# Will this change to a Trainium2 kernel pass its check?

The kernel runs 3 model parts in a row (glmedge, zamba, falcon3) on the 8 cores of one Trainium2 chip. It is written with Tile and Bass and kept as a source tree under src/, which a build step joins into one file. The check builds it, runs it in the instruction-level simulator with the race detector on, and compares the outputs with a reference. The source before the change passes.

## The change

~~~diff
--- a/src/common/sems.py
+++ b/src/common/sems.py
@@ -1,7 +1,7 @@
 from types import SimpleNamespace
 from src.common import exchange, stream
 NAMES = """
-    const_dve const_pool early angles small steps vec_pe vec_dve x0 x1 x2
+    const_dve const_pool early angles small steps wk wv vec_pe vec_dve x0 x1 x2
     prep_pe prep_dve tab_dve tab_pe tab_act own_act own_pool stat_act norm_act norm_pe bc_act
     qkv_pe qkv_act qkv_dve perm_pe v_act
     att_pe att_max att_act att_dve att_tp att_pt att_pv att_mix
--- a/src/falcon3/plan.py
+++ b/src/falcon3/plan.py
@@ -12,5 +12,5 @@
     ("part", "weights", S5 + 3264, [128, 256], BF16), ("fsum", "keys", 4096, [128, 2, 512], F32), ("fy", "keys", 8192, [128, 16, 2, 16], BF16),
 ]
 K, V, Q, WK, WV, O = (8, 9), (3, 2), (10, 0), 11, 1, (8, 9)
-FULL_K, FULL_V, FULL_Q, FULL_WK, FULL_WV, FULL_O = (32, 64), (96, 96), (64, 96), 32, 96, (64, 96)
+FULL_K, FULL_V, FULL_Q, FULL_WK, FULL_WV, FULL_O = (32, 64), (96, 96), (64, 64), 32, 96, (64, 96)
 
--- a/src/glmedge/loads.py
+++ b/src/glmedge/loads.py
@@ -1,12 +1,16 @@
 from src.common import exchange, stream
-from src.glmedge import plan
+from src.glmedge import plan, prep
 def _w(k, name):
     return k.ins["glmedge_" + name]
 def first(k):
     to = stream.view(k, plan.WKV, 2, 16, 128)
-    kv = (plan.WKV, None, [(to[:, i], _w(k, n).rearrange("(p k) c -> p k c", k=16)) for i, n in enumerate(("w_k", "w_v"))])
+    kv = [(to[:, i], _w(k, n).rearrange("(p k) c -> p k c", k=16)) for i, n in enumerate(("w_k", "w_v"))]
+    k.sp.dma_start(out=kv[0][0], in_=kv[0][1]).then_inc(k.s.wk, 16)
     to, of = stream.view(k, plan.WQ, 16, 256), _w(k, "w_q").rearrange("(p k) c -> p k c", k=16)
-    return [kv, (plan.WQ, None, [(to[:, a:a + 8, :], of[:, a:a + 8, :]) for a in (0, 8)])]
+    stream.emit(k, [(plan.WQ, None, [(to[:, a:a + 8, :], of[:, a:a + 8, :]) for a in (0, 8)])])
+    prep.fetch(k, 1)
+    k.sp.dma_start(out=kv[1][0], in_=kv[1][1]).then_inc(k.s.wv, 16)
+    prep.fetch(k, 2)
 def _columns(k, first, half, free=(None, None)):
     to, out = stream.area(k, first, 3, 2, 16, 384), []
     for i, name in enumerate(("w_gate", "w_up")):
--- a/src/glmedge/plan.py
+++ b/src/glmedge/plan.py
@@ -13,5 +13,5 @@
     ("sq", "scratch", 11776, [128, 2, 2, 128], BF16),
 ]
 WKV, WQ, WO, WGU, WD = 0, 1, 2, (3, 6), (9, 10, 0)
-FULL_WD = (32, 32, 64)
+FULL_WD = (32, 32, 32)
 
--- a/src/glmedge/prep.py
+++ b/src/glmedge/prep.py
@@ -13,14 +13,14 @@
     k.dve.wait_ge(s.angles, 32)
     for to, of in ((t.cosd, t.cosn), (t.sind, t.sinn)):
         k.dve.tensor_copy(to[:, :, 0:64].rearrange("p b (i two) -> p b i two", two=2), of[:].unsqueeze(3).to_broadcast([128, 3, 32, 2])).then_inc(s.tab_dve, 1)
-def transpose(k, b):
+def transpose(k, b, span=range(4)):
     t, s = k.t, k.s
     chunks = t.x[:, b, :].rearrange("p (q k) -> p q k", k=16)
     if b == 0:
         k.pe.wait_ge(s.const_dve, consts.IDENT)
         k.dve.wait_ge(s.tab_dve, 1)
     k.pe.wait_ge((s.x0, s.x1, s.x2)[b], 16)
-    for g in range(4):
+    for g in span:
         n, half = 4 * b + g, k.bank[g % 2][:].bitcast(BF16)
         if n >= 2:
             k.pe.wait_ge(s.prep_dve, n - 1)
@@ -37,11 +37,12 @@
     k.act.wait_ge(k.s.stat_act, b + 1)
     k.act.wait_ge(k.s.const_dve, consts.IDENT)
     norm.root(k, slice(b, b + 1), 2048, k.t.eps6, 2 * b)
-def scale_tables(k):
+def scale_tables(k, b):
     k.dve.wait_ge(k.s.tab_act, 2)
-    k.dve.wait_ge(k.s.bc_act, 3)
+    k.dve.wait_ge(k.s.bc_act, b + 1)
     for table in (k.t.cosT, k.t.sinT):
-        k.dve.tensor_tensor(out=table[:], in0=table[:], in1=k.t.bc[:, 0:3, :].rearrange("p b t -> p (b t)"), op=OP.mult).then_inc(k.s.tab_dve, 1)
+        part = table[:, b * 128:(b + 1) * 128]
+        k.dve.tensor_tensor(out=part, in0=part, in1=k.t.bc[:, b, :], op=OP.mult).then_inc(k.s.tab_dve, 1)
 def warm(k, n):
     k.pe.wait_ge(k.s.const_dve, 1)
     for _ in range(n):
@@ -59,6 +60,7 @@
 def own(k):
     t, s, half = k.t, k.s, k.bank[5][:].bitcast(BF16)
     k.pe.wait_ge(s.small, vectors.SMALL)
+    k.pe.wait_ge(s.bc_act, 3)
     for m in range(2):
         for b in range(3):
             k.pe.transpose(half[:, m * 384 + b * 128:m * 384 + (b + 1) * 128], t.xown[:, b, m * 128:(m + 1) * 128], t.ident[:])
--- a/src/glmedge/qkv.py
+++ b/src/glmedge/qkv.py
@@ -7,7 +7,7 @@
     x, out = t.xg[:, :, b * 128:(b + 1) * 128], ps[:, i * 128:(i + 1) * 128]
     if i == 0:
         if b == 0:
-            k.pe.wait_ge(s.full[plan.WKV], 32)
+            k.pe.wait_ge(s.wk, 16)
         elif b == 2:
             k.pe.wait_ge(s.v_act, 1)
         k.pe.wait_ge(s.prep_dve, 4 * b + 4)
@@ -17,6 +17,8 @@
         w = kv[:, 0] if i == 0 else q[:, :, i * 128 - 128:i * 128]
         matmul.run(k, out, [(w[:, c, :], x[:, c, :]) for c in range(16)])
         return
+    if b == 0:
+        k.pe.wait_ge(s.wv, 16)
     matmul.run(k, out, [(x[:, c, :], kv[:, 1, c, :]) for c in range(16)]).then_inc(s.qkv_pe, 1)
     k.act.wait_ge(s.qkv_pe, b + 1)
     if b == 2:
@@ -32,7 +34,7 @@
     k.pe.wait_ge(s.qkv_dve, 3 * b)
     k.pe.matmul(ps[:, 0:384], t.perm[:], t.raw[:, b % 2].rearrange("p i t -> p (i t)"), start=True, stop=True).then_inc(s.perm_pe, 1)
     k.dve.wait_ge(s.qkv_act, b + 1)
-    k.dve.wait_ge(s.tab_dve, 5)
+    k.dve.wait_ge(s.tab_dve, 5 + 2 * b)
     k.dve.wait_ge(s.qkv_dve, 3 * b)
     k.dve.tensor_tensor(out=t.ra[:], in0=t.raw[:, b % 2], in1=table(t.cosT), op=OP.mult).then_inc(s.qkv_dve, 1)
     k.dve.wait_ge(s.perm_pe, b + 1)
--- a/src/schedule.py
+++ b/src/schedule.py
@@ -12,40 +12,47 @@
 FRONT, REAR = (0, 1), (2, 3)
 def start(k):
     vectors.gain(k)
-    for b in range(3):
-        prep.fetch(k, b)
+    prep.fetch(k, 0)
     vectors.angles(k)
-    stream.emit(k, loads.first(k))
+    loads.first(k)
     vectors.load(k)
     for layer_loads in (loads.early, vectors.steps, loads.late, zloads.early, floads.keys, zloads.last, floads.loads, floads.last):
         stream.emit(k, layer_loads(k))
     k.act.preload_act_table_set(norm.TABLE)
     consts.emit(k)
     prep.gain(k)
+def rotary(k, b):
+    norm.spread(k, b, 5, 2 * b + 2)
+    prep.scale_tables(k, b)
+    qkv.rotate(k, b)
 def glmedge(k):
     prep.warm(k, 24)
-    for b in range(3):
-        prep.transpose(k, b)
-        prep.statistics(k, b)
+    prep.transpose(k, 0)
+    prep.statistics(k, 0)
+    prep.warm(k, 16)
+    qkv.project(k, 0, 0)
     prep.double(k)
     prep.turn_tables(k)
-    norm.spread(k, 0, 5, 6, 3)
-    prep.scale_tables(k)
-    prep.warm(k, 40)
-    for i in range(4):
-        qkv.project(k, 0, i)
+    qkv.project(k, 0, 1)
+    qkv.project(k, 0, 2)
+    prep.transpose(k, 1)
+    qkv.project(k, 0, 3)
     qkv.values(k, 0)
+    prep.statistics(k, 1)
     qkv.project(k, 1, 0)
-    qkv.rotate(k, 0)
+    rotary(k, 0)
+    prep.transpose(k, 2, FRONT)
     qkv.project(k, 1, 1)
+    prep.transpose(k, 2, REAR)
     qkv.project(k, 1, 2)
     attention.scores(k, 0)
     attention.exponents(k, 0)
     attention.divide(k, 0)
     qkv.project(k, 1, 3)
     qkv.values(k, 1)
+    prep.statistics(k, 2)
     qkv.project(k, 2, 0)
-    qkv.rotate(k, 1)
+    rotary(k, 1)
     attention.transpose(k, 0)
     qkv.project(k, 2, 1)
     attention.mix(k, 0)
@@ -56,7 +63,7 @@
     qkv.project(k, 2, 3)
     qkv.values(k, 2)
     attention.transpose(k, 1)
-    qkv.rotate(k, 2)
+    rotary(k, 2)
     attention.mix(k, 1)
     prep.own(k)
     attention.scores(k, 2)
~~~

## Review

The diff replaces one call norm.spread(k, 0, 5, 6, 3) with a per-block rotary and splits prep.scale_tables. The first question is what src/glmedge/prep.py holds for fetch, transpose, statistics, scale_tables, double, turn_tables and own, and which semaphore counts each of them waits on.

~~~text
$ cat -n src/glmedge/prep.py | sed -n '1,80p'
1	from src.common import consts, norm, vectors
2	from src.common.types import AF, BF16, OP
3	from src.glmedge import plan
4	def fetch(k, b):
5	    sem = (k.s.x0, k.s.x1, k.s.x2)[b]
6	    k.sp.dma_start(out=k.t.x[:, b, :], in_=k.ins["glmedge_x"][b * 128:(b + 1) * 128, :]).then_inc(sem, 16)
7	def gain(k):
8	    t, s = k.t, k.s
9	    k.dve.wait_ge(s.early, 16)
10	    k.dve.tensor_copy(t.gainf[:], t.gain[:]).then_inc(s.tab_dve, 1)
11	def double(k):
12	    t, s = k.t, k.s
13	    k.dve.wait_ge(s.angles, 32)
14	    for to, of in ((t.cosd, t.cosn), (t.sind, t.sinn)):
15	        k.dve.tensor_copy(to[:, :, 0:64].rearrange("p b (i two) -> p b i two", two=2), of[:].unsqueeze(3).to_broadcast([128, 3, 32, 2])).then_inc(s.tab_dve, 1)
16	def transpose(k, b):
17	    t, s = k.t, k.s
18	    chunks = t.x[:, b, :].rearrange("p (q k) -> p q k", k=16)
19	    if b == 0:
20	        k.pe.wait_ge(s.const_dve, consts.IDENT)
21	        k.dve.wait_ge(s.tab_dve, 1)
22	    k.pe.wait_ge((s.x0, s.x1, s.x2)[b], 16)
23	    for g in range(4):
24	        n, half = 4 * b + g, k.bank[g % 2][:].bitcast(BF16)
25	        if n >= 2:
26	            k.pe.wait_ge(s.prep_dve, n - 1)
27	        for i in range(4):
28	            last = k.pe.transpose(half[:, i * 128:(i + 1) * 128], chunks[:, :, 4 * g + i], t.ident[:])
29	        last.then_inc(s.prep_pe, 1)
30	        k.dve.wait_ge(s.prep_pe, n + 1)
31	        k.dve.tensor_tensor(out=t.xg[:, 4 * g:4 * g + 4, b * 128:(b + 1) * 128], in0=half[:, 0:512].rearrange("p (i t) -> p i t", i=4),
32	                            in1=t.gainf[:, 4 * g:4 * g + 4].unsqueeze(2).to_broadcast([128, 4, 128]), op=OP.mult).then_inc(s.prep_dve, 1)
33	def statistics(k, b):
34	    k.act.wait_ge((k.s.x0, k.s.x1, k.s.x2)[b], 16)
35	    k.act.wait_ge(k.s.stat_act, b)
36	    k.act.activation(k.t.junk[:], k.t.x[:, b, :], AF.Square, accum_out=k.t.ss[:, b:b + 1]).then_inc(k.s.stat_act, 1)
37	    k.act.wait_ge(k.s.stat_act, b + 1)
38	    k.act.wait_ge(k.s.const_dve, consts.IDENT)
39	    norm.root(k, slice(b, b + 1), 2048, k.t.eps6, 2 * b)
40	def scale_tables(k):
41	    k.dve.wait_ge(k.s.tab_act, 2)
42	    k.dve.wait_ge(k.s.bc_act, 3)
43	    for table in (k.t.cosT, k.t.sinT):
44	        k.dve.tensor_tensor(out=table[:], in0=table[:], in1=k.t.bc[:, 0:3, :].rearrange("p b t -> p (b t)"), op=OP.mult).then_inc(k.s.tab_dve, 1)
45	def warm(k, n):
46	    k.pe.wait_ge(k.s.const_dve, 1)
47	    for _ in range(n):
48	        k.pe.matmul(k.bank[7][:, 0:128], k.t.ones[:], k.t.ones[:], start=True, stop=True)
49	def turn_tables(k):
50	    t, s = k.t, k.s
51	    k.pe.wait_ge(s.tab_dve, 3)
52	    for i, (bank, of, to) in enumerate(((4, t.cosd, t.cosT), (6, t.sind, t.sinT))):
53	        half = k.bank[bank][:].bitcast(BF16)
54	        for b in range(3):
55	            last = k.pe.transpose(half[:, b * 128:(b + 1) * 128], of[:, b, :], t.ident[:])
56	        last.then_inc(s.tab_pe, 1)
57	        k.act.wait_ge(s.tab_pe, i + 1)
58	        k.act.copy(to[:], half[:, 0:384]).then_inc(s.tab_act, 1)
59	def own(k):
60	    t, s, half = k.t, k.s, k.bank[5][:].bitcast(BF16)
61	    k.pe.wait_ge(s.small, vectors.SMALL)
62	    for m in range(2):
63	        for b in range(3):
64	            k.pe.transpose(half[:, m * 384 + b * 128:m * 384 + (b + 1) * 128], t.xown[:, b, m * 128:(m + 1) * 128], t.ident[:])
65	    vectors.turn(k, half[:, 768:800])
66	    k.act.wait_ge(s.vec_pe, 1)
67	    k.act.copy(t.vec[:], half[:, 768:800]).then_inc(s.own_act, 1)
68	    k.act.copy(t.xT[:], half[:, 0:768].rearrange("p (m t) -> p m t", m=2)).then_inc(s.own_act, 1)
69	    k.pool.wait_ge(s.own_act, 2)
70	    for m in range(2):
71	        k.pool.tensor_scalar(out=t.xTg[:, m, :], in0=t.xT[:, m, :], scalar1=t.vec[:, vectors.GM + m:vectors.GM + m + 1], scalar2=None, op0=OP.mult).then_inc(s.own_pool, 1)
~~~

In prep.py transpose uses banks 0 and 1, turn_tables banks 4 and 6, warm bank 7, own bank 5; scale_tables waited for bc_act 3. Named in the diff, norm.spread gets bank 5, 2 * b + 2 in place of 6 and no longer the trailing 3. What do spread and norm.root in src/common/norm.py wait on and write?

~~~text
$ cat -n src/common/norm.py | sed -n '1,60p'
1	from src.common.types import AF, F32
2	TABLE = "natural_log_exp_and_others"
3	PLAN = [
4	    ("ss", "state", 13824, [128, 12], F32), ("rs", "state", 13888, [128, 12], F32), ("eight", "state", 13952, [128, 8], F32),
5	    ("bc", "state", 9216, [128, 6, 128], F32),
6	]
7	def gathered(k, n, parts, width, eps):
8	    k.act.wait_ge(k.s.norm_act, 3 * n - 3)
9	    k.act.activation(k.t.eight[:], parts, AF.Copy, accum_out=k.t.ss[:, n:n + 1]).then_inc(k.s.norm_act, 1)
10	    root(k, slice(n, n + 1), width, eps, 3 * n - 2)
11	def root(k, cols, width, eps, before):
12	    t, s = k.t, k.s
13	    k.act.wait_ge(s.norm_act, before)
14	    k.act.activation(t.rs[:, cols], t.ss[:, cols], AF.Ln, bias=eps[:], scale=1.0 / width).then_inc(s.norm_act, 1)
15	    k.act.wait_ge(s.norm_act, before + 1)
16	    k.act.activation(t.rs[:, cols], t.rs[:, cols], AF.Exp, scale=-0.5).then_inc(s.norm_act, 1)
17	def spread(k, n, bank, ready, count=1, first=0):
18	    t, s, ps = k.t, k.s, k.bank[bank][:, first:first + 128 * count]
19	    k.pe.wait_ge(s.norm_act, ready)
20	    k.pe.wait_ge(s.bc_act, n)
21	    for i in range(count):
22	        last = k.pe.matmul(ps[:, i * 128:(i + 1) * 128], t.rs[:, n + i:n + i + 1].to_broadcast([128, 128]), t.identf[:], start=True, stop=True)
23	    last.then_inc(s.norm_pe, count)
24	    k.act.wait_ge(s.norm_pe, n + count)
25	    k.act.copy(t.bc[:, n % 6:n % 6 + count, :], ps.rearrange("p (i t) -> p i t", i=count)).then_inc(s.bc_act, count)
26	def partial(k, squares, out, last=True):
27	    blocks = squares.shape[1]
28	    for m in range(blocks):
29	        ins = k.pe.matmul(out, squares[:, m, :], k.t.ones[:, 0:1], start=m == 0, stop=m == blocks - 1)
30	    if last:
31	        ins.then_inc(k.s.ss_pe, 1)
32	def attach(k, count, ps, message):
33	    k.dve.wait_ge(k.s.ss_pe, count)
34	    k.dve.tensor_copy(message.bitcast(F32), ps).then_inc(k.s.ss_dve, 1)
~~~

In norm.py spread waits norm_act ready and bc_act n on k.pe, writes PSUM of the given bank, and lines 24-25 copy it to t.bc on k.act and raise bc_act by count. The diff also moves qkv.project. Which banks, tiles and counts does src/glmedge/qkv.py use around these calls?

~~~text
$ cat -n src/glmedge/qkv.py | sed -n '1,60p'
1	from src.common import consts, matmul, stream
2	from src.common.types import AF, OP
3	from src.glmedge import plan
4	def project(k, b, i):
5	    t, s, ps = k.t, k.s, k.bank[2 + b % 2]
6	    kv, q = stream.view(k, plan.WKV, 2, 16, 128), stream.view(k, plan.WQ, 16, 256)
7	    x, out = t.xg[:, :, b * 128:(b + 1) * 128], ps[:, i * 128:(i + 1) * 128]
8	    if i == 0:
9	        if b == 0:
10	            k.pe.wait_ge(s.full[plan.WKV], 32)
11	        elif b == 2:
12	            k.pe.wait_ge(s.v_act, 1)
13	        k.pe.wait_ge(s.prep_dve, 4 * b + 4)
14	    elif (i, b) == (1, 0):
15	        k.pe.wait_ge(s.full[plan.WQ], 32)
16	    if i < 3:
17	        w = kv[:, 0] if i == 0 else q[:, :, i * 128 - 128:i * 128]
18	        matmul.run(k, out, [(w[:, c, :], x[:, c, :]) for c in range(16)])
19	        return
20	    matmul.run(k, out, [(x[:, c, :], kv[:, 1, c, :]) for c in range(16)]).then_inc(s.qkv_pe, 1)
21	    k.act.wait_ge(s.qkv_pe, b + 1)
22	    if b == 2:
23	        k.act.wait_ge(s.qkv_dve, 3)
24	    k.act.copy(t.raw[:, b % 2], ps[:, 0:384].rearrange("p (i t) -> p i t", i=3)).then_inc(s.qkv_act, 1)
25	def rotate(k, b):
26	    t, s, ps = k.t, k.s, k.bank[4]
27	    three, cols = [128, 3, 128], slice(b * 128, (b + 1) * 128)
28	    table = lambda a: a[:, cols].unsqueeze(1).to_broadcast(three)
29	    k.pe.wait_ge(s.const_dve, consts.PERM)
30	    k.pe.wait_ge(s.tab_act, 2)
31	    k.pe.wait_ge(s.qkv_act, b + 1)
32	    k.pe.wait_ge(s.qkv_dve, 3 * b)
33	    k.pe.matmul(ps[:, 0:384], t.perm[:], t.raw[:, b % 2].rearrange("p i t -> p (i t)"), start=True, stop=True).then_inc(s.perm_pe, 1)
34	    k.dve.wait_ge(s.qkv_act, b + 1)
35	    k.dve.wait_ge(s.tab_dve, 5)
36	    k.dve.wait_ge(s.qkv_dve, 3 * b)
37	    k.dve.tensor_tensor(out=t.ra[:], in0=t.raw[:, b % 2], in1=table(t.cosT), op=OP.mult).then_inc(s.qkv_dve, 1)
38	    k.dve.wait_ge(s.perm_pe, b + 1)
39	    k.dve.tensor_tensor(out=t.rb[:], in0=ps[:, 0:384].rearrange("p (i t) -> p i t", i=3), in1=table(t.sinT), op=OP.mult).then_inc(s.qkv_dve, 1)
40	    k.dve.wait_ge(s.qkv_dve, 3 * b + 2)
41	    k.dve.tensor_tensor(out=t.rot[:, :, cols], in0=t.ra[:], in1=t.rb[:], op=OP.add).then_inc(s.qkv_dve, 1)
42	def values(k, b):
43	    k.act.wait_ge(k.s.norm_act, 2 * b + 2)
44	    k.act.activation(k.t.v[:, b, :], k.bank[2 + b % 2][:, 384:512], AF.Copy, scale=k.t.rs[:, b:b + 1]).then_inc(k.s.v_act, 1)
~~~

norm.py gave the waits of spread; the diff moves calls in src/schedule.py. What is the old order of calls in start and glmedge, and what follows rotary(k, 2), so that the per-engine order of the attention calls can be followed?

~~~text
$ cat -n src/schedule.py | sed -n '1,80p'
1	from src.common import consts, norm, outputs, stream, vectors
2	from src.common.kernel import Kernel
3	from src.glmedge import attention, down, ffn, loads, oproj, prep, qkv
4	from src.falcon3 import attend, final, keys, tokens
5	from src.falcon3 import loads as floads
6	from src.falcon3 import oproj as foproj
7	from src.falcon3 import qkv as fqkv
8	from src.zamba import conv, dt, gate, link, project, scan
9	from src.zamba import loads as zloads
10	from src.zamba import oproj as zoproj
11	from src.zamba import prep as zprep
12	FRONT, REAR = (0, 1), (2, 3)
13	def start(k):
14	    vectors.gain(k)
15	    for b in range(3):
16	        prep.fetch(k, b)
17	    vectors.angles(k)
18	    stream.emit(k, loads.first(k))
19	    vectors.load(k)
20	    for layer_loads in (loads.early, vectors.steps, loads.late, zloads.early, floads.keys, zloads.last, floads.loads, floads.last):
21	        stream.emit(k, layer_loads(k))
22	    k.act.preload_act_table_set(norm.TABLE)
23	    consts.emit(k)
24	    prep.gain(k)
25	def glmedge(k):
26	    prep.warm(k, 24)
27	    for b in range(3):
28	        prep.transpose(k, b)
29	        prep.statistics(k, b)
30	    prep.double(k)
31	    prep.turn_tables(k)
32	    norm.spread(k, 0, 5, 6, 3)
33	    prep.scale_tables(k)
34	    prep.warm(k, 40)
35	    for i in range(4):
36	        qkv.project(k, 0, i)
37	    qkv.values(k, 0)
38	    qkv.project(k, 1, 0)
39	    qkv.rotate(k, 0)
40	    qkv.project(k, 1, 1)
41	    qkv.project(k, 1, 2)
42	    attention.scores(k, 0)
43	    attention.exponents(k, 0)
44	    attention.divide(k, 0)
45	    qkv.project(k, 1, 3)
46	    qkv.values(k, 1)
47	    qkv.project(k, 2, 0)
48	    qkv.rotate(k, 1)
49	    attention.transpose(k, 0)
50	    qkv.project(k, 2, 1)
51	    attention.mix(k, 0)
52	    qkv.project(k, 2, 2)
53	    attention.scores(k, 1)
54	    attention.exponents(k, 1)
55	    attention.divide(k, 1)
56	    qkv.project(k, 2, 3)
57	    qkv.values(k, 2)
58	    attention.transpose(k, 1)
59	    qkv.rotate(k, 2)
60	    attention.mix(k, 1)
61	    prep.own(k)
62	    attention.scores(k, 2)
63	    attention.exponents(k, 2)
64	    attention.divide(k, 2)
65	    oproj.project(k, 0)
66	    attention.transpose(k, 2)
67	    attention.mix(k, 2)
68	    oproj.residual(k, 0)
69	    oproj.project(k, 1)
70	    oproj.hand_over(k, 0)
71	    oproj.residual(k, 1)
72	    oproj.project(k, 2)
73	    oproj.hand_over(k, 1)
74	    oproj.residual(k, 2)
75	    feed(k, 0, lambda: (oproj.hand_over(k, 2), oproj.tell(k)))
76	    feed(k, 1)
77	    feed(k, 2)
78	    feed(k, 3)
79	    feed(k, 4)
80	    down.project(k, 0, FRONT + REAR)
~~~

schedule.py shows rotary(k, 1) and rotary(k, 2) falling between attention calls, and norm.spread in them writes bank 5, while old spread finished before all attention calls. Which banks do the attention calls of src/glmedge/attention.py write and read, and does any wait protect bank 5 or banks 0 and 1, where prep.transpose(k, 2) now runs late?

~~~text
$ cat -n src/glmedge/attention.py | sed -n '1,75p'
1	from src.common import consts, exchange, softmax
2	from src.common.types import BF16
3	from src.glmedge import plan
4	def scores(k, b):
5	    t, s, n = k.t, k.s, (b + 1) * 128
6	    if b == 0:
7	        k.pe.wait_ge(s.const_pool, consts.MASKS)
8	        k.pe.wait_ge(s.tab_act, 2)
9	    k.pe.wait_ge(s.qkv_dve, 3 * b + 3)
10	    for h in range(2):
11	        ps, u = k.bank[6 + h], 2 * b + h
12	        if b > 0:
13	            k.pe.wait_ge(s.att_act, u - 1)
14	        k.pe.matmul(ps[:, :n], t.rot[:, 1 + h, b * 128:(b + 1) * 128], t.rot[:, 0, :n], start=True, stop=False)
15	        k.pe.matmul(ps[:, n - 128:n], t.ident[:], t.mask[:], start=False, stop=True).then_inc(s.att_pe, 1)
16	def exponents(k, b):
17	    t, s, n, two = k.t, k.s, (b + 1) * 128, slice(2 * b, 2 * b + 2)
18	    k.dve.wait_ge(s.att_pe, 2 * b + 2)
19	    softmax.shift(k, k.psum[:, 6:8, 0:n], [t.stat[:, i, two] for i in range(4)], plan.SCALE, s.att_max, 2 * b)
20	    k.act.wait_ge(s.att_max, 2 * b + 2)
21	    for u in (2 * b, 2 * b + 1):
22	        softmax.exponent(k, t.p[:, u, :n], k.bank[6 + u % 2][:, :n], t.stat[:, 1, u:u + 1], t.stat[:, 2, u:u + 1], plan.SCALE).then_inc(s.att_act, 1)
23	def divide(k, b):
24	    t, s, n, two = k.t, k.s, (b + 1) * 128, slice(2 * b, 2 * b + 2)
25	    k.dve.wait_ge(s.att_act, 2 * b + 2)
26	    rows = [(t.p[:, u, :n], t.stat[:, 3, u:u + 1]) for u in (2 * b, 2 * b + 1)]
27	    softmax.divide(k, rows, [t.stat[:, i, two] for i in range(4)], s.att_dve, 3 * b)
28	def transpose(k, b):
29	    t, s, half = k.t, k.s, k.bank[0][:].bitcast(BF16)
30	    k.pe.wait_ge(s.prep_dve, 12)
31	    k.pe.wait_ge(s.att_pt, b)
32	    for h in range(2):
33	        k.pe.wait_ge(s.att_dve, 3 * b + h + 2)
34	        for r in range(b + 1):
35	            last = k.pe.transpose(half[:, h * 384 + r * 128:h * 384 + (r + 1) * 128], t.p[:, 2 * b + h, r * 128:(r + 1) * 128], t.ident[:])
36	    last.then_inc(s.att_tp, 1)
37	    k.act.wait_ge(s.att_tp, b + 1)
38	    k.act.copy(t.pT[:, :, 0:b + 1, b * 128:(b + 1) * 128], half[:, 0:768].rearrange("p (h r t) -> p h r t", h=2, r=3)[:, :, 0:b + 1, :]).then_inc(s.att_pt, 1)
39	def mix(k, b):
40	    t, s, ps = k.t, k.s, k.bank[1]
41	    k.pe.wait_ge(s.v_act, b + 1)
42	    k.pe.wait_ge(s.att_mix, b)
43	    k.pe.wait_ge(s.att_pt, b + 1)
44	    for h in range(2):
45	        for r in range(b + 1):
46	            last = k.pe.matmul(ps[:, h * 128:(h + 1) * 128], t.v[:, r, :], t.pT[:, h, r, b * 128:(b + 1) * 128], start=r == 0, stop=r == b)
47	    last.then_inc(s.att_pv, 1)
48	    k.act.wait_ge(s.att_pv, b + 1)
49	    k.act.copy(t.m_mix[:, b, :], ps[:, 0:256]).then_inc(s.att_mix, 1)
50	    k.pool.wait_ge(s.att_mix, b + 1)
51	    exchange.send(k, exchange.MIX, b, t.m_mix[:, b, :], s.sent)
~~~

attention.py uses banks 6 and 7, then 0 after prep_dve 12, and 1, so bank 5 is not touched by it. The diff takes WKV off the counted full semaphore of slot 0 and lowers FULL_WD and FULL_Q. Which slots, FULL values and full or tab_dve, bc_act, norm_act, stat_act waits exist over src/?

~~~text
$ grep -rnE '\.full\b|FULL|tab_dve|bc_act|stat_act|norm_act, [0-9]|norm\.(spread|gathered)' src
src/schedule.py:32:    norm.spread(k, 0, 5, 6, 3)
src/common/norm.py:8:    k.act.wait_ge(k.s.norm_act, 3 * n - 3)
src/common/norm.py:9:    k.act.activation(k.t.eight[:], parts, AF.Copy, accum_out=k.t.ss[:, n:n + 1]).then_inc(k.s.norm_act, 1)
src/common/norm.py:14:    k.act.activation(t.rs[:, cols], t.ss[:, cols], AF.Ln, bias=eps[:], scale=1.0 / width).then_inc(s.norm_act, 1)
src/common/norm.py:16:    k.act.activation(t.rs[:, cols], t.rs[:, cols], AF.Exp, scale=-0.5).then_inc(s.norm_act, 1)
src/common/norm.py:20:    k.pe.wait_ge(s.bc_act, n)
src/common/norm.py:25:    k.act.copy(t.bc[:, n % 6:n % 6 + count, :], ps.rearrange("p (i t) -> p i t", i=count)).then_inc(s.bc_act, count)
src/common/stream.py:25:            k.sp.dma_start(out=out, in_=source).then_inc(k.s.full[slot], 16)
src/common/sems.py:5:    prep_pe prep_dve tab_dve tab_pe tab_act own_act own_pool stat_act norm_act norm_pe bc_act
src/common/sems.py:22:    s.full = ring("full", stream.SLOTS)
src/zamba/project.py:12:            k.pe.wait_ge(s.full[plan.PG], plan.FULL_PG)
src/zamba/project.py:14:                k.pe.wait_ge(s.full[plan.V[i]], plan.FULL_V[i])
src/zamba/project.py:28:    norm.gathered(k, 6 + b, exchange.sums(k, exchange.X2, b), 2048, k.t.eps5)
src/zamba/project.py:32:    norm.spread(k, 6 + b, 5, 18 + 3 * b)
src/zamba/project.py:36:    k.dve.wait_ge(s.bc_act, 7 + b)
src/zamba/project.py:45:                k.pe.wait_ge(s.full[plan.Z[i]], plan.FULL_Z[i])
src/zamba/dt.py:14:    k.dve.wait_ge(s.norm_act, 24)
src/zamba/gate.py:31:        k.pe.wait_ge(s.bc_act, 9)
src/zamba/gate.py:34:        k.pe.wait_ge(s.bc_act, 10)
src/zamba/plan.py:19:FULL_PG, FULL_V, FULL_Z, FULL_O = 64, (64, 64), (64, 32), (64, 64)
src/zamba/oproj.py:8:            k.pe.wait_ge(s.full[plan.O[i]], plan.FULL_O[i])
src/zamba/oproj.py:26:    norm.gathered(k, 9 + b, exchange.sums(k, exchange.ZPART, b), 4096, t.eps5)
src/zamba/oproj.py:31:    norm.spread(k, 9 + b, 5, 27 + 3 * b, first=256)
src/zamba/oproj.py:32:    k.dve.wait_ge(s.bc_act, 10 + b)
src/glmedge/down.py:8:            k.pe.wait_ge(s.full[plan.WD[i]], plan.FULL_WD[i])
src/glmedge/down.py:47:    k.pe.wait_ge(k.s.bc_act, (7, 7, 9)[b])
src/glmedge/plan.py:16:FULL_WD = (32, 32, 64)
src/glmedge/ffn.py:10:    norm.gathered(k, 3 + b, exchange.sums(k, exchange.X1, b), 2048, k.t.eps6)
src/glmedge/ffn.py:13:    norm.spread(k, 3 + b, 5, 3 * b + 9)
src/glmedge/ffn.py:17:        k.pe.wait_ge(s.full[plan.WGU[half] + up], 32)
src/glmedge/ffn.py:34:    k.dve.wait_ge(s.bc_act, 4 + b)
src/glmedge/qkv.py:10:            k.pe.wait_ge(s.full[plan.WKV], 32)
src/glmedge/qkv.py:15:        k.pe.wait_ge(s.full[plan.WQ], 32)
src/glmedge/qkv.py:35:    k.dve.wait_ge(s.tab_dve, 5)
src/glmedge/qkv.py:43:    k.act.wait_ge(k.s.norm_act, 2 * b + 2)
src/glmedge/prep.py:10:    k.dve.tensor_copy(t.gainf[:], t.gain[:]).then_inc(s.tab_dve, 1)
src/glmedge/prep.py:15:        k.dve.tensor_copy(to[:, :, 0:64].rearrange("p b (i two) -> p b i two", two=2), of[:].unsqueeze(3).to_broadcast([128, 3, 32, 2])).then_inc(s.tab_dve, 1)
src/glmedge/prep.py:21:        k.dve.wait_ge(s.tab_dve, 1)
src/glmedge/prep.py:35:    k.act.wait_ge(k.s.stat_act, b)
src/glmedge/prep.py:36:    k.act.activation(k.t.junk[:], k.t.x[:, b, :], AF.Square, accum_out=k.t.ss[:, b:b + 1]).then_inc(k.s.stat_act, 1)
(52 lines in all)
~~~

The same diff line puts plan.WKV outside stream.emit, so what emit adds to slots matters. What does src/common/stream.py do for a slot, such as its waits, semaphores, engine queue and increments?

~~~text
$ cat -n src/common/stream.py | sed -n '1,60p'
1	from src.common import exchange
2	from src.common.types import BF16
3	SLOTS, SLOT_BYTES, LATE = 12, 8192, 11
4	PLAN = [
5	    ("weights", "weights", 0, [128, LATE, SLOT_BYTES // 2], BF16),
6	    ("late", "gather", exchange.SPARE, [128, SLOT_BYTES // 2], BF16),
7	]
8	def view(k, slot, *dims):
9	    flat = k.t.weights[:, slot, :] if slot < LATE else k.t.late[:]
10	    n = 1
11	    for d in dims:
12	        n *= d
13	    names = " ".join(f"d{j}" for j in range(len(dims)))
14	    return flat[:, 0:n].rearrange(f"p ({names}) -> p {names}", **{f"d{j}": d for j, d in enumerate(dims)})
15	def area(k, slot, count, *dims):
16	    flat = k.t.weights[:, slot:slot + count, :].rearrange("p s c -> p (s c)")
17	    names = " ".join(f"d{j}" for j in range(len(dims)))
18	    return flat.rearrange(f"p ({names}) -> p {names}", **{f"d{j}": d for j, d in enumerate(dims)})
19	def emit(k, loads):
20	    for slot, free, parts in loads:
21	        if free is not None:
22	            k.sp.wait_ge(*free)
23	        assert len(parts) == 2
24	        for out, source in parts:
25	            k.sp.dma_start(out=out, in_=source).then_inc(k.s.full[slot], 16)
~~~

prep.statistics(k, 2) now runs after attention calls and turn_tables runs between projections, so live ranges of t.junk, t.cosd, t.sind and t.x changed. Where does src/glmedge/plan.py place these tiles and which ones share bytes?

~~~text
$ cat -n src/glmedge/plan.py | sed -n '1,20p'
1	from src.common.types import BF16, F32
2	SCALE = 0.088388348
3	PLAN = [
4	    ("x", "gather", 12384, [128, 3, 2048], BF16), ("xg", "gather", 24768, [128, 16, 384], BF16),
5	    ("xT", "state", 0, [128, 2, 384], BF16), ("xTg", "state", 1536, [128, 2, 384], F32), ("x1", "state", 4608, [128, 2, 384], F32),
6	    ("x2", "state", 7680, [128, 2, 384], BF16), ("hid", "message", 12928, [128, 6, 384], BF16),
7	    ("p", "keys", 0, [128, 6, 384], BF16), ("pT", "keys", 4608, [128, 2, 3, 384], BF16), ("junk", "keys", 9216, [128, 2048], BF16),
8	    ("cosd", "keys", 13312, [128, 3, 128], BF16), ("sind", "keys", 14080, [128, 3, 128], BF16), ("stat", "keys", 14848, [128, 4, 6], F32),
9	    ("cosT", "scratch", 0, [128, 384], F32), ("sinT", "scratch", 1536, [128, 384], F32), ("raw", "scratch", 3072, [128, 2, 3, 128], BF16),
10	    ("ra", "scratch", 5632, [128, 3, 128], F32), ("rb", "scratch", 7168, [128, 3, 128], F32), ("rot", "scratch", 8704, [128, 3, 384], BF16),
11	    ("v", "scratch", 11008, [128, 3, 128], BF16),
12	    ("gs", "scratch", 0, [128, 2, 384], F32), ("us", "scratch", 3072, [128, 2, 384], F32), ("silu", "scratch", 6144, [128, 2, 384], F32),
13	    ("sq", "scratch", 11776, [128, 2, 2, 128], BF16),
14	]
15	WKV, WQ, WO, WGU, WD = 0, 1, 2, (3, 6), (9, 10, 0)
16	FULL_WD = (32, 32, 64)
~~~

stream.py lines 19-25 give full[slot] 32 per emitted load, with free waits from the loads; plan.py puts junk in keys 9216, x in gather 12384 and raw in scratch 3072. Late statistics(k, 2) still reads x and writes junk: which tiles and offsets of gather, keys and state over src/ share those bytes, and what is SPARE?

~~~text
$ grep -rnE '"(gather|keys|message)", |SPARE|^(MIX|X1)|state", (9|1[0-9])|^(PG|FULL|K|WKV)[ ,]' src
src/common/norm.py:4:    ("ss", "state", 13824, [128, 12], F32), ("rs", "state", 13888, [128, 12], F32), ("eight", "state", 13952, [128, 8], F32),
src/common/norm.py:5:    ("bc", "state", 9216, [128, 6, 128], F32),
src/common/outputs.py:3:PLAN = [("nat", "state", 12288, [128, 3, 256], BF16)]
src/common/stream.py:6:    ("late", "gather", exchange.SPARE, [128, SLOT_BYTES // 2], BF16),
src/common/vectors.py:6:    ("cosn", "const", 5664, [128, 3, 32], BF16), ("sinn", "const", 5856, [128, 3, 32], BF16), ("xown", "state", 12288, [128, 3, 256], BF16),
src/common/exchange.py:2:MIX, X1, PART, X2, ZPART = range(5)
src/common/exchange.py:7:SPARE = 12384
src/common/exchange.py:10:    ("g_mix", "gather", 0, [128, 3, 8, 256], BF16), ("g_x2", "gather", 0, [128, 3, 8, 258], BF16),
src/common/exchange.py:11:    ("g_x1", "gather", 12384, [128, 3, 8, 258], BF16), ("g_part", "gather", 24768, [128, 3, 8, 258], BF16),
src/common/exchange.py:12:    ("m_mix", "message", 0, [128, 3, 256], BF16), ("m_x1", "message", 1536, [128, 3, 258], BF16),
src/common/exchange.py:13:    ("m_x2", "message", 3104, [128, 3, 258], BF16), ("m_part", "message", 4672, [128, 2, 8, 258], BF16),
src/zamba/plan.py:4:    ("zs", "gather", 20576, [128, 2, 512], BF16),
src/zamba/plan.py:9:    ("ga", "state", 0, [128, 512], BF16), ("gg", "state", 1024, [128, 512], BF16), ("gq", "state", 2048, [128, 4, 128], BF16),
src/zamba/plan.py:15:    ("mg", "message", 0, [128, 2, 4, 128], BF16),
src/zamba/plan.py:16:    ("x3", "message", 12928, [128, 2, 384], BF16),
src/zamba/plan.py:18:PG, V, Z, O = 2, (1, 3), (4, 5), (6, 7)
src/glmedge/plan.py:4:    ("x", "gather", 12384, [128, 3, 2048], BF16), ("xg", "gather", 24768, [128, 16, 384], BF16),
src/glmedge/plan.py:5:    ("xT", "state", 0, [128, 2, 384], BF16), ("xTg", "state", 1536, [128, 2, 384], F32), ("x1", "state", 4608, [128, 2, 384], F32),
src/glmedge/plan.py:6:    ("x2", "state", 7680, [128, 2, 384], BF16), ("hid", "message", 12928, [128, 6, 384], BF16),
src/glmedge/plan.py:7:    ("p", "keys", 0, [128, 6, 384], BF16), ("pT", "keys", 4608, [128, 2, 3, 384], BF16), ("junk", "keys", 9216, [128, 2048], BF16),
src/glmedge/plan.py:8:    ("cosd", "keys", 13312, [128, 3, 128], BF16), ("sind", "keys", 14080, [128, 3, 128], BF16), ("stat", "keys", 14848, [128, 4, 6], F32),
src/glmedge/plan.py:15:WKV, WQ, WO, WGU, WD = 0, 1, 2, (3, 6), (9, 10, 0)
src/falcon3/plan.py:5:    ("kT", "keys", 0, [128, 16, 2, 258], BF16), ("qm", "keys", 16512, [128, 2, 4, 136], BF16), ("yo", "keys", 0, [32, 2048], BF16),
src/falcon3/plan.py:6:    ("m_x3", "message", 16000, [128, 8, 96], BF16), ("xr", "message", 14464, [128, 8, 96], BF16),
src/falcon3/plan.py:12:    ("part", "weights", S5 + 3264, [128, 256], BF16), ("fsum", "keys", 4096, [128, 2, 512], F32), ("fy", "keys", 8192, [128, 16, 2, 16], BF16),
src/falcon3/plan.py:14:K, V, Q, WK, WV, O = (8, 9), (3, 2), (10, 0), 11, 1, (8, 9)
~~~

plan.py showed that WKV is slot 0, also the last of WD, so the free waits decide when slot 0 is overwritten. In src/glmedge/loads.py, touched by the diff, what waits hold the later loads of slot 0 and of other areas until their readers are done?

~~~text
$ cat -n src/glmedge/loads.py | sed -n '1,50p'
1	from src.common import exchange, stream
2	from src.glmedge import plan
3	def _w(k, name):
4	    return k.ins["glmedge_" + name]
5	def first(k):
6	    to = stream.view(k, plan.WKV, 2, 16, 128)
7	    kv = (plan.WKV, None, [(to[:, i], _w(k, n).rearrange("(p k) c -> p k c", k=16)) for i, n in enumerate(("w_k", "w_v"))])
8	    to, of = stream.view(k, plan.WQ, 16, 256), _w(k, "w_q").rearrange("(p k) c -> p k c", k=16)
9	    return [kv, (plan.WQ, None, [(to[:, a:a + 8, :], of[:, a:a + 8, :]) for a in (0, 8)])]
10	def _columns(k, first, half, free=(None, None)):
11	    to, out = stream.area(k, first, 3, 2, 16, 384), []
12	    for i, name in enumerate(("w_gate", "w_up")):
13	        of = _w(k, name).rearrange("(k p) c -> p k c", p=128)[:, :, 384 * half:384 * half + 384]
14	        out.append((first + i, free[i], [(to[:, i, a:a + 8, :], of[:, a:a + 8, :]) for a in (0, 8)]))
15	    return out
16	def early(k):
17	    to, of = stream.view(k, plan.WO, 16, 256), _w(k, "w_o").rearrange("(k p) c -> p k c", p=128)
18	    return [(plan.WO, None, [(to[:, a:a + 8, :], of[:, a:a + 8, :]) for a in (0, 8)])] + _columns(k, plan.WGU[0], 0, (None, (k.s.recv[exchange.MIX][0], 16)))
19	def late(k):
20	    k.sp.wait_ge(k.s.recv[exchange.X1][2], 16)
21	    out, of = _columns(k, plan.WGU[1], 1), _w(k, "w_down").rearrange("(j p) c -> p j c", p=128)
22	    for i, free in enumerate((None, None, (k.s.qkv_pe, 3))):
23	        to = stream.view(k, plan.WD[i], 2, 2048)
24	        out.append((plan.WD[i], free, [(to[:, j], of[:, 2 * i + j]) for j in range(2)]))
25	    return out
~~~

Start in schedule.py calls vectors.gain, vectors.angles and vectors.load around the moved prep.fetch and loads.first. In src/common/vectors.py, which queue, semaphores and tiles do they use, and does any of them rest on the older order of the fetches or import a module of glmedge?

~~~text
$ cat -n src/common/vectors.py | sed -n '1,60p'
1	import concourse.bass as bass
2	from src.common.types import BF16, F32
3	PLAN = [
4	    ("rows", "const", 4864, [32, 128], BF16), ("vec", "const", 5120, [128, 32], F32), ("heads", "const", 5248, [128, 3, 8], BF16),
5	    ("gain", "const", 5312, [128, 16], BF16), ("gainf", "const", 5344, [128, 16], F32), ("wdt", "const", 5408, [128, 16, 8], BF16),
6	    ("cosn", "const", 5664, [128, 3, 32], BF16), ("sinn", "const", 5856, [128, 3, 32], BF16), ("xown", "state", 12288, [128, 3, 256], BF16),
7	]
8	GM, ZA, GO, FA, COS, SIN, TAPS = 0, 2, 4, 8, 10, 11, 12
9	SMALL = 16 * 16
10	def gain(k):
11	    k.sp.dma_start(out=k.t.gain[:], in_=k.ins["glmedge_g_a"].rearrange("(p k) -> p k", k=16)).then_inc(k.s.early, 16)
12	def angles(k):
13	    for tile, name in ((k.t.cosn, "cos"), (k.t.sinn, "sin")):
14	        k.sp.dma_start(out=tile[:], in_=k.ins["glmedge_" + name].rearrange("(b p) i -> p b i", p=128)).then_inc(k.s.angles, 16)
15	def load(k):
16	    t, ins = k.t, k.ins
17	    put = lambda out, source: k.sp.dma_start(out=out, in_=source).then_inc(k.s.small, 16)
18	    put(t.xown[:], ins["glmedge_x"].rearrange("(b p) d -> p b d", p=128)[:, :, bass.ds(k.pid * 256, 256)])
19	    for row, n, name in ((GM, 2, "glmedge_g_m"), (ZA, 2, "zamba_g_a"), (GO, 4, "zamba_g_o"), (FA, 2, "falcon3_g_a")):
20	        put(t.rows[row:row + n, :], ins[name].rearrange("(m p) -> m p", p=128))
21	    put(t.rows[COS:COS + 1, :], ins["falcon3_cos"][:, :])
22	    put(t.rows[SIN:SIN + 1, :], ins["falcon3_sin"][:, :])
23	    taps, pair = ins["zamba_taps"], k.pid // 2
24	    for b in range(4):
25	        put(t.rows[TAPS + 4 * b:TAPS + 4 * b + 4, :], taps[:, bass.ds(k.pid * 512 + b * 128, 128)])
26	    put(t.rows[TAPS + 16:TAPS + 20, 0:64], taps[:, bass.ds(pair * 64 + 4096, 64)])
27	    put(t.rows[TAPS + 16:TAPS + 20, 64:128], taps[:, bass.ds(pair * 64 + 4352, 64)])
28	    for i, name in enumerate(("dt_bias", "a_log", "skip")):
29	        put(t.heads[:, i, :], ins["zamba_" + name][:].unsqueeze(0).to_broadcast([128, 8]))
30	def steps(k):
31	    k.sp.dma_start(out=k.t.wdt[:], in_=k.ins["zamba_w_dt"].rearrange("(k p) c -> p k c", p=128)).then_inc(k.s.steps, 16)
32	    return []
33	def turn(k, half):
34	    k.pe.wait_ge(k.s.small, SMALL)
35	    k.pe.transpose(half, k.t.rows[:], k.t.ident[0:32, 0:32]).then_inc(k.s.vec_pe, 1)
~~~

The prior lines show g_x1 at gather 12384 over x, slot 0 reloaded after qkv_pe 3, and vectors.py importing only bass and src.common.types. Open are the sources of identf and the upper columns of cosd, and how semaphores are allocated: which lines set these?

~~~text
$ grep -rnE 'identf|cosd|sind|cosn|semaphore|def ring|ring\(|NAMES|recv\[|await|exchange\.(MIX|X1)|IDENT|PERM|clear' src
src/common/norm.py:22:        last = k.pe.matmul(ps[:, i * 128:(i + 1) * 128], t.rs[:, n + i:n + i + 1].to_broadcast([128, 128]), t.identf[:], start=True, stop=True)
src/common/consts.py:3:    ("ident", "const", 0, [128, 128], BF16), ("identf", "const", 256, [128, 128], F32), ("tri", "const", 768, [128, 128], F32),
src/common/consts.py:8:IDENT, PERM, TRI, MASKS, PICK, QM = 10, 12, 3, 5, 9, 10
src/common/consts.py:13:    made(pool.memset(t.identf[:], 0.0))
src/common/consts.py:18:    done(dve.memset(t.cosd[:], 1.0))
src/common/consts.py:19:    done(dve.memset(t.sind[:], 0.0))
src/common/consts.py:24:    made(pool.affine_select(out=t.identf[:], in_=t.identf[:], compare_op=OP.not_equal, fill=1.0, base=0, pattern=[[-1, 128]], channel_multiplier=1))
src/common/consts.py:26:    done(dve.tensor_copy(t.ident[:], t.identf[:]))
src/common/consts.py:27:    dve.wait_ge(s.const_dve, IDENT)
src/common/util.py:17:        self.identf = self.const.tile([128, 128], F32, name="identf")
src/common/util.py:25:        nc.gpsimd.memset(self.identf[:], 0.0)
src/common/util.py:26:        nc.gpsimd.affine_select(out=self.identf[:], in_=self.identf[:], compare_op=OP.not_equal, fill=1.0, base=0, pattern=[[-1, 128]], channel_multiplier=1)
src/common/util.py:27:        nc.vector.tensor_copy(self.ident[:], self.identf[:])
src/common/util.py:55:            self.nc.tensor.matmul(ps[:, b * 128:(b + 1) * 128], rs[:, b:b + 1].to_broadcast([128, 128]), self.identf[:], start=True, stop=True)
src/common/vectors.py:6:    ("cosn", "const", 5664, [128, 3, 32], BF16), ("sinn", "const", 5856, [128, 3, 32], BF16), ("xown", "state", 12288, [128, 3, 256], BF16),
src/common/vectors.py:13:    for tile, name in ((k.t.cosn, "cos"), (k.t.sinn, "sin")):
src/common/exchange.py:26:    out, here = place(k, kind, b)[:, :, 0:message.shape[-1]], k.s.recv[kind][b]
src/common/sems.py:3:NAMES = """
src/common/sems.py:19:    for name in NAMES.split():
src/common/sems.py:20:        setattr(s, name, tc.alloc_semaphore(name))
src/common/sems.py:21:    ring = lambda name, n: [tc.alloc_semaphore(f"{name}{i}") for i in range(n)]
src/common/sems.py:22:    s.full = ring("full", stream.SLOTS)
src/common/sems.py:23:    s.recv = [ring("recv_" + name, 3) for name in exchange.KIND]
src/common/sems.py:24:    s.part_sent = ring("part_sent", 2)
src/common/sems.py:25:    s.y_here, s.y_done = ring("y_here", 6), ring("y_done", 6)
src/common/sems.py:26:    s.credit = ring("credit", exchange.CREDITS)
src/zamba/project.py:19:        k.pe.wait_ge(s.recv[exchange.X2][b], 16)
src/zamba/project.py:27:    k.act.wait_ge(k.s.recv[exchange.X2][b], 16)
src/zamba/oproj.py:25:    k.act.wait_ge(s.recv[exchange.ZPART][b], 16)
src/zamba/oproj.py:27:    k.pe.wait_ge(s.recv[exchange.ZPART][b], 16)
src/glmedge/down.py:23:    k.pe.wait_ge(s.recv[exchange.PART][b], 16)
src/glmedge/plan.py:8:    ("cosd", "keys", 13312, [128, 3, 128], BF16), ("sind", "keys", 14080, [128, 3, 128], BF16), ("stat", "keys", 14848, [128, 4, 6], F32),
src/glmedge/attention.py:51:    exchange.send(k, exchange.MIX, b, t.m_mix[:, b, :], s.sent)
src/glmedge/ffn.py:9:    k.act.wait_ge(k.s.recv[exchange.X1][b], 16)
src/glmedge/ffn.py:10:    norm.gathered(k, 3 + b, exchange.sums(k, exchange.X1, b), 2048, k.t.eps6)
src/glmedge/ffn.py:24:    k.pe.wait_ge(s.recv[exchange.X1][b], 16)
src/glmedge/ffn.py:25:    x, w = exchange.place(k, exchange.X1, b), stream.area(k, plan.WGU[half], 3, 2, 16, 384)
src/glmedge/loads.py:18:    return [(plan.WO, None, [(to[:, a:a + 8, :], of[:, a:a + 8, :]) for a in (0, 8)])] + _columns(k, plan.WGU[0], 0, (None, (k.s.recv[exchange.MIX][0], 16)))
src/glmedge/loads.py:20:    k.sp.wait_ge(k.s.recv[exchange.X1][2], 16)
src/glmedge/qkv.py:29:    k.pe.wait_ge(s.const_dve, consts.PERM)
(50 lines in all)
~~~

The last grep showed identf and ident built before const_dve IDENT, cosd and sind preset by dve in consts.py, and semaphores allocated by name in sems.py. Banks, table counts, full counts, x and junk lifetimes and engine order were followed on read lines; the semaphore limit, the X1 sender's wait and the compute code of softmax stay unread. Does the changed kernel pass?

## Verdict

1. The change splits the WKV load onto wk and wv, and interleaves transposes, statistics, spreads and table scaling with projections.
2. Slot 0: WKV no longer raises full[0]. WD makes it 32 and falcon3's Q makes it 64, matching both new constants; zamba's PG, V, Z, O omit slot 0. The overwrite waits for qkv_pe 3 (loads.py:22).
3. Bank 5: spread waits for bc_act n (norm.py:20), so each spread's copy precedes the next spread's write. Formerly one spread came first. The own call now waits for bc_act 3. Attention uses banks 6, 7, 0, 1; bank 0 waits for prep_dve 12.
4. Tables: tab_dve is 3 after double, then two per block, so 5 + 2b names exactly block b. bc_act b + 1 and norm_act 2b + 2 cover their inputs.
5. Memory: junk (keys 9216-13312) touches neither p, pT nor cosd. The g_x1 area overlaps x, but transpose(k, 2) and statistics(k, 2) precede mix(k, 0) on k.pe and k.act, thus before its MIX is sent. That X1 needs every core's MIX is likely; its wait was not read, so this stays open.
6. Deadlock: spread(b) needs statistics(b), which stands earlier on k.act; scale_tables follows the copy; the perm matmul of rotary(k, 0) precedes transpose(k, 2). SP issues all x loads before its MIX wait. No cycle appears.
7. The weightiest risk, the late x reads against X1, likely closes. The semaphore limit was not read.

Forecast: passes.

## The check

~~~text
tile_stack_glmedge_zamba_falcon3.py: 41 modules, 1574 lines
Relative error of output 0 in the simulator: 4.443e-03
Relative error of output 1 in the simulator: 6.790e-03
Relative error of output 2 in the simulator: 7.848e-03
1 passed
~~~

## What the pass rests on

The check passed, which leaves open which wait carries the change. In the lines read, spread(2) now copies bank 5 on k.act at norm.py:25 shortly before prep.own transposes into bank 5 on k.pe. Does the added bc_act wait alone order these two?

In prep.own, the wait of k.pe for bc_act 3 holds the transposes into bank 5 until the k.act copy of rotary(k, 2) has read it into t.bc. The waits of k.pe between that spread and prep.own are for const_dve PERM, tab_act 2, qkv_act 3, qkv_dve 6, v_act 2, att_mix 1 and att_pt 2. Those raised on k.act (tab_act, qkv_act, v_act, att_mix, att_pt) have the awaited increments before that copy; qkv_dve is raised on k.dve, and its count 6 is reached in rotary(k, 1). Without bc_act 3 the transposes of xown likely race with the copy's read.

~~~diff
--- a/src/glmedge/prep.py
+++ b/src/glmedge/prep.py
@@ -60,7 +60,6 @@
 def own(k):
     t, s, half = k.t, k.s, k.bank[5][:].bitcast(BF16)
     k.pe.wait_ge(s.small, vectors.SMALL)
-    k.pe.wait_ge(s.bc_act, 3)
     for m in range(2):
         for b in range(3):
             k.pe.transpose(half[:, m * 384 + b * 128:m * 384 + (b + 1) * 128], t.xown[:, b, m * 128:(m + 1) * 128], t.ident[:])
~~~

The run should then fail on PSUM bank 5, between a transpose written by k.pe at prep.py in own and the k.act copy of norm.py:25 for block 2.

~~~text
tile_stack_glmedge_zamba_falcon3.py: 41 modules, 1573 lines
E   concourse.bass_interp.WorkerRaceCondition: Worker process crashed during simulation: 1 (exit code 1), 2 (exit code 1), 3 (exit code 1), 4 (exit code 1), 5 (exit code 1), 6 (exit code 1), 7 (exit code 1), 8 (exit code 1)
E   Worker 1 raised bass_rust.PsumBankConflict: PSUM bank conflict (core 0): PE WRITE(psum) and the earlier Activation READ(psum) both use PSUM bank 5, partitions 0-31, and nothing orders them: the earlier instruction is Activation instruction #27 and engine PE is only synchronized with Activation instructions through #26. Two engines may not access one 2048-byte PSUM bank within the same 32-partition quadrant at the same time, reads included and whether or not their bytes overlap (here partitions 0-127 on Activation and 0-127 on PE): the bank is one single-ported RAM per partition and the hardware does not arbitrate. On trn2 the NEFF runs to completion and NRT reports TRAINIUM_NC_ERROR_TYPE_PSUM_COLLISION (NRT_EXEC_COMPLETED_WITH_ERR, code 1004), a colliding read can return corrupted data and a colliding Activation or DVE write is mostly dropped; measured for every pairing of a PE write, an Activation read or write and a DVE read or write in one block, clean across quadrants and across banks. Order the two with a semaphore wait, or put them on different banks. (neuron-cc's scheduler
E   Prior Instruction I-843 : ACT TensorCopy wait:S[norm_pe]>=3 out=[dt.float32@timed_kernel/bc_124_set+256:[[768, 128], [1, 128]]] in=[dt.float32@psum_set+2560:[[4096, 128], [1, 128]]]  update:S[bc_act]++1 layer=timed_kernel
E   Current Instruction I-873 :  PE Matmult wait:S[small]>=256 out=[dt.bfloat16@psum_set+5120:[[8192, 128], [1, 128]]] in=[dt.bfloat16@timed_kernel/ident_101_set:[[128, 128], [1, 128]], dt.bfloat16@timed_kernel/xown_120_set:[[768, 128], [1, 128]]] start_tensor_calc=True stop_tensor_calc=True is_transpose=True tile_size=(128, 128) tile_position=(0, 0)  layer=timed_kernel
E   Prior READ AP: PhysicalAccessPattern(ap=[[4096, 128], [1, 128]], offset=2560, dtype=dt.float32, dynamic_ap_info=None, memref='psum', memsetref='psum_set', shape_register=None, bass_ap=None)
E   Current WRITE AP: PhysicalAccessPattern(ap=[[8192, 128], [1, 128]], offset=5120, dtype=dt.bfloat16, dynamic_ap_info=None, memref='psum', memsetref='psum_set', shape_register=None, bass_ap=None)
E   Prior Instruction Traceback:
E     File "test_sim_stack_glmedge_zamba_falcon3.py", line 1161, in test_tile_stack_glmedge_zamba_falcon3
E       _rtest()
E     File "test_sim_stack_glmedge_zamba_falcon3.py", line 867, in test_tile_stack_glmedge_zamba_falcon3
E       _ret = tile_stack_glmedge_zamba_falcon3_kernel(tc, ins, outs)
E     File "src/main.py:16, in tile_stack_glmedge_zamba_falcon3_kernel
E       schedule__run(tc, ins, outs)
E     File "src/schedule.py:218, in schedule__run
E       schedule__glmedge(k)
E     File "src/schedule.py:66, in schedule__glmedge
E       schedule__rotary(k, 2)
E     File "src/schedule.py:25, in schedule__rotary
E       common_norm__spread(k, b, 5, 2 * b + 2)
E     File "src/common/norm.py:25, in common_norm__spread
E       k.act.copy(t.bc[:, n % 6:n % 6 + count, :], ps.rearrange("p (i t) -> p i t", i=count)).then_inc(s.bc_act, count)
E   Current Instruction Traceback:
E     File "test_sim_stack_glmedge_zamba_falcon3.py", line 1161, in test_tile_stack_glmedge_zamba_falcon3
E       _rtest()
E     File "test_sim_stack_glmedge_zamba_falcon3.py", line 867, in test_tile_stack_glmedge_zamba_falcon3
E       _ret = tile_stack_glmedge_zamba_falcon3_kernel(tc, ins, outs)
E     File "src/main.py:16, in tile_stack_glmedge_zamba_falcon3_kernel
E       schedule__run(tc, ins, outs)
E     File "src/schedule.py:218, in schedule__run
E       schedule__glmedge(k)
E     File "src/schedule.py:68, in schedule__glmedge
E       glmedge_prep__own(k)
E     File "src/glmedge/prep.py:65, in glmedge_prep__own
E       k.pe.transpose(half[:, m * 384 + b * 128:m * 384 + (b + 1) * 128], t.xown[:, b, m * 128:(m + 1) * 128], t.ident[:])
E   (The other workers' errors are in this exception's `raised`, and on stderr.)
1 failed
~~~

## Why

In the changed kernel, norm.spread for block 2 ends with a k.act copy of bank 5 into t.bc (src/common/norm.py:25), and prep.own then transposes xown into bank 5 on k.pe. The added wait of k.pe for bc_act 3 orders the two: with that wait alone removed, worker 1 raised PsumBankConflict between that copy and the transpose at prep.py:65, with nothing ordering them. The runs do not isolate the wk and wv waits, the tab_dve counts or the lowered full counts.

Bank 5 failed where k.pe was synchronized with k.act only through the instruction before the copy, and held where a k.pe wait ahead of own's transposes was met by an increment made by that copy or by a later k.act instruction.

Read before the verdict: src/glmedge/prep.py:1-80, src/common/norm.py:1-60, src/glmedge/qkv.py:1-60, src/schedule.py:1-80, src/glmedge/attention.py:1-75, src/common/stream.py:1-60, src/glmedge/plan.py:1-20, src/glmedge/loads.py:1-50, src/common/vectors.py:1-60.
